# Will this change to a Trainium2 kernel pass its check?

The kernel runs 3 model parts in a row (opt, t5dec, granited) on the 8 cores of one Trainium2 chip. It is written with Tile and Bass and kept as a source tree under src/, which a build step joins into one file. The check builds it, runs it in the instruction-level simulator with the race detector on, and compares the outputs with a reference. The source before the change passes.

## The change

~~~diff
--- a/src/common/vectors.py
+++ b/src/common/vectors.py
@@ -1,10 +1,10 @@
 from src.common.consts import boot, const
 from src.common.kit import BF16, F32, G, J, P
 class ByFeature:
-    def __init__(self, kit, vectors):
-        self.kit, self.count = kit, {name: v.shape[0] for name, v in vectors.items()}
+    def __init__(self, kit, name, vectors, ring):
+        self.kit, self.name, self.count = kit, name, {name: v.shape[0] for name, v in vectors.items()}
         self.rows = J * sum(self.count.values())
-        self.raw = kit.arena.tile("row", [self.rows, 4 * P], BF16, 1)
+        self.raw = kit.arena.place(f"raw_{name}", kit.arena.plan[ring][0], [self.rows, 4 * P], BF16)
         at = 0
         for name, v in vectors.items():
             n = J * self.count[name]
@@ -16,7 +16,7 @@
         cols = self.raw[:].rearrange("n (p g) -> n g p", g=G)
         for g in range(G):
             kit.nc.tensor.transpose(ps[:, g * rows : (g + 1) * rows], cols[:, g, :], kit.ident[:rows, :rows])
-        out = const(kit, "v_features", [P, rows // J, J * G], F32)
+        out = const(kit, f"v_{self.name}", [P, rows // J, J * G], F32)
         kit.nc.vector.tensor_copy(out=out[:].rearrange("p n (j g) -> p (n j) g", g=G), in_=ps[:, : G * rows].rearrange("p (g n) -> p n g", g=G))
         at, parts = 0, {}
         for name, n in self.count.items():
--- a/src/opt/chain.py
+++ b/src/opt/chain.py
@@ -8,15 +8,17 @@
 from src.opt.config import CHUNKS, EPS, LAYERS, SCALE
 class Opt:
     def __init__(self, kit):
-        self.kit, self.xs, self.v, self.done, self.result = kit, None, None, Counter(), {}
+        self.kit, self.xs, self.v, self.done, self.result = kit, None, {}, Counter(), {}
         self.stage = Counter()
         self.hids = Permits(2)
     def own_tokens(self):
-        yield from self.kit.stream.need("optxown")
-        yield lambda: self.done[0, "projected"] > 0
+        yield from self.kit.stream.need("optown")
         self.xs = intake.own_tokens(self.kit)
     def take_vectors(self, v):
-        kit, self.v = self.kit, v
+        kit = self.kit
+        self.v |= v
+        if "b_q" not in v:
+            return
         b = const(kit, "o_bq8", [P, LAYERS, 2], F32)
         kit.nc.vector.tensor_scalar(out=b[:], in0=v["b_q"], scalar1=SCALE, scalar2=None, op0=ALU.mult)
         v["b_q"] = b
@@ -32,7 +34,6 @@
         return (yield from residual.share(self.kit, CHUNK, h, c))
     def added(self, c, l, step, bias, m, name):
         kit, tiles = self.kit, range(m.shape[1])
-        yield lambda: self.xs is not None
         new = residual.own(kit, CHUNK, 2 * c + step)
         residual.add_bias(kit, CHUNK, self.xs[c], self.v[bias][:, l, :], new)
         reads = [m, *kit.stream.tiles[name]]
@@ -42,10 +43,11 @@
     def chain(self, c):
         kit, s, done = self.kit, self.kit.stream, self.done
         for l in range(LAYERS):
-            if l:
+            if l or c:
+                yield lambda: self.xs is not None
                 h = yield from self.normed(c, l, "g_a", "b_a")
             else:
-                h = yield from intake.normed(kit, c, lambda: self.v and (self.v["g_a"][:, 0, :], self.v["b_a"][:, 0, :]))
+                h = yield from intake.normed(kit, lambda: (self.v["g_a"][:, 0, :], self.v["b_a"][:, 0, :]))
             yield lambda: l == 0 or done[l - 1, "attended"] == CHUNKS
             if c == 0:
                 self.cache = attention.Cache(kit)
--- a/src/opt/intake.py
+++ b/src/opt/intake.py
@@ -5,25 +5,19 @@
 from src.common.weave import Soon
 from src.opt.config import CHUNKS, EPS
 OWN = CHUNKS * CHUNK.n
-STAGED = [("row", 0), ("t_ck", 0), ("t_cv", 0)]
-def rows(kit, c):
-    ring, k = STAGED[c]
-    tile = kit.arena.place(f"x_rows{c}", kit.arena.plan[ring][k], [P, D], BF16)
-    src = kit.ins["opt_x"][c * P : (c + 1) * P, :]
-    kit.stream.fill(tile, [(tile[:, a : a + D // 2], src[:, a : a + D // 2]) for a in (0, D // 2)])
+WARM = 36
+def first_rows(kit):
+    tile = kit.arena.place("x_rows", kit.arena.plan["t_ck"][0], [P, D], BF16)
+    kit.stream.fill(tile, [(tile[:, a : a + D // 2], kit.ins["opt_x"][:P, a : a + D // 2]) for a in (0, D // 2)])
     return tile
 def own_rows(kit):
     raw = kit.arena.place("x_raw", kit.arena.plan["o_hid"][0], [OWN, D], BF16)
     x, pid = kit.ins["opt_x"], kit.nc.sync.partition_id()
     spans = [(0, FIRST, 0), (FIRST, CHUNK.n - FIRST, CORES * FIRST)] + [(c * CHUNK.n, CHUNK.n, c * P) for c in (1, 2)]
-    for at, own, first in spans:
-        kit.nc.sync.dma_start(out=raw[at : at + own, :], in_=x[bass.ds(pid * own + first, own), :])
+    kit.stream.fill(raw, [(raw[at : at + own, :], x[bass.ds(pid * own + first, own), :]) for at, own, first in spans])
     return raw
-def plan(kit, *names):
-    for n in names:
-        kit.stream.plan(f"optx{n}", 0, lambda n=n: own_rows(kit) if n == "own" else rows(kit, n))
 def own_tokens(kit):
-    raw, ps, out = kit.stream.get("optxown"), kit.arena.turn(), []
+    raw, ps, out = kit.stream.get("optown"), kit.arena.turn(), []
     for k, cols in enumerate(by_feature(raw[:])):
         kit.flip(ps[:, k * OWN : (k + 1) * OWN], cols)
     turned = ps[:, : 16 * OWN].rearrange("p (k c i) -> p c k i", c=CHUNKS, i=CHUNK.n)
@@ -32,20 +26,24 @@
         kit.nc.vector.tensor_copy(out=CHUNK.grid(x[:]), in_=turned[:, c])
         out.append(x)
     return out
-def normed(kit, c, gain_bias):
-    nc, out = kit.nc, kit.boxes.full(c)
-    yield from kit.stream.need(f"optx{c}")
-    x = kit.stream.get(f"optx{c}")
+def warm(kit):
+    acc = kit.arena.acc()
+    for n in range(WARM):
+        kit.nc.tensor.matmul(acc[:, :P], lhsT=kit.ident[:], rhs=kit.ident[:], start=True, stop=True)
+def normed(kit, gain_bias):
+    nc, out = kit.nc, kit.boxes.full(0)
+    yield from kit.stream.need("optx")
+    x = kit.stream.get("optx")
     norm.rows(kit, x[:], EPS)
     yield Soon(5.5)
-    yield lambda: gain_bias() is not None
+    warm(kit)
     gain, bias = gain_bias()
-    order, cols, slots = kit.ident if c else kit.order_0, by_feature(x[:]), CHUNK.slots(out)
+    cols, slots = by_feature(x[:]), CHUNK.slots(out)
     for first in range(0, len(cols), 4):
         acc, tiles = kit.arena.acc(), range(first, first + 4)
         parts = [acc[:, (k - first) * P : (k - first + 1) * P] for k in tiles]
         for k, part in zip(tiles, parts):
-            kit.mm(part, cols[k], order[:])
+            kit.mm(part, cols[k], kit.order_0[:])
         for k, part in zip(tiles, parts):
             g, b = gain[:, k : k + 1], bias[:, k : k + 1]
             if first % 8:
--- a/src/opt/weights.py
+++ b/src/opt/weights.py
@@ -1,17 +1,18 @@
 from src.common import vectors
 from src.common.kit import G, J, P
-def features(kit):
-    return {n: kit.ins["opt_" + n] for n in ("g_a", "b_a", "b_o", "g_m", "b_m", "b_down")}
+FIRST_VECTORS = ("g_a", "b_a")
+def features(kit, first):
+    return {n: kit.ins["opt_" + n] for n in (FIRST_VECTORS if first else ("b_o", "g_m", "b_m", "b_down"))}
 def biases(kit):
-    i = kit.ins
-    rows = [i["opt_" + n].rearrange("l (a p) -> (l a) p", p=P) for n in ("b_q", "b_k", "b_v")]
-    parts = [vectors.interleaved(kit, "b_up", i["opt_b_up"]), vectors.transposed(kit, "b_qkv", rows)]
-    yield [next(p) for p in parts]
-    up, cols = [next(p) for p in parts]
-    v = {"b_up": up}
-    for n, name in enumerate(("b_q", "b_k", "b_v")):
-        v[name] = cols[:, 4 * n : 4 * n + 4].rearrange("p (l a) -> p l a", a=2)
-    yield v
+    rows = [kit.ins["opt_" + n].rearrange("l (a p) -> (l a) p", p=P) for n in ("b_q", "b_k", "b_v")]
+    part = vectors.transposed(kit, "b_qkv", rows)
+    yield next(part)
+    cols = next(part)
+    yield {n: cols[:, 4 * a : 4 * a + 4].rearrange("p (l a) -> p l a", a=2) for a, n in enumerate(("b_q", "b_k", "b_v"))}
+def hidden_biases(kit):
+    part = vectors.interleaved(kit, "b_up", kit.ins["opt_b_up"])
+    yield next(part)
+    yield {"b_up": next(part)}
 def by_feature(w):
     return w.rearrange("(j p g) n -> p j (g n)", j=J, g=G)
 def square(kit, w):
--- a/src/schedule.py
+++ b/src/schedule.py
@@ -37,7 +37,7 @@
     def __init__(self, kit):
         self.kit = kit
         consts.identity(kit)
-        self.features = ByFeature(kit, opt_weights.features(kit) | t5_weights.features(kit))
+        self.features = ByFeature(kit, "first", opt_weights.features(kit, True), "n_sq")
         self.biases = opt_weights.biases(kit)
         next(self.biases)
         consts.make(kit)
@@ -46,12 +46,10 @@
         self.loads()
     def loads(self):
         kit = self.kit
-        intake.plan(kit, 0)
-        opt_weights.plan_attention(kit, 0, "vk")
-        intake.plan(kit, "own", 1)
-        opt_weights.plan_attention(kit, 0, "q")
-        intake.plan(kit, 2)
-        opt_weights.plan_attention(kit, 0, "o")
+        kit.stream.plan("optx", 0, lambda: intake.first_rows(kit))
+        opt_weights.plan_attention(kit, 0, "v")
+        kit.stream.plan("optown", 0, lambda: intake.own_rows(kit))
+        opt_weights.plan_attention(kit, 0, "kqo")
         opt_weights.plan_up(kit, 0)
         kit.stream.plan("slower", 0, kit.stream.slower)
         t5_weights.plan_source_weights(kit)
@@ -73,13 +71,19 @@
         for c in (1, 2):
             w.add(lambda c=c: CHUNKS + self.opt.stage[c], self.opt.chain(c))
         w.add(LATE, self.turn_vectors())
-        w.add(LATE, self.opt.own_tokens())
+        w.add(CHUNKS - 1, self.opt.own_tokens())
         w.add(LATE, self.outputs())
         w.run()
     def turn_vectors(self):
-        self.vectors = self.features.turn()
-        yield
-        self.opt.take_vectors(self.vectors | next(self.biases))
+        kit = self.kit
+        yield 1.9
+        self.opt.take_vectors(self.features.turn() | next(self.biases))
+        features = ByFeature(kit, "features", opt_weights.features(kit, False) | t5_weights.features(kit), "row")
+        biases = opt_weights.hidden_biases(kit)
+        next(biases)
+        yield 12.0
+        self.vectors = features.turn()
+        self.opt.take_vectors(self.vectors | next(biases))
     def prepare(self):
         kit = self.kit
         yield lambda: self.opt.done[0, "projected"] == 3
~~~

## Review

The diff moves raw vector tiles onto other placements and hands the copies of the own-token rows to stream.fill. This read asks how src/schedule.py orders loads, tasks and the stream before the change.

~~~text
$ cat -n src/schedule.py | sed -n '1,80p'
1	from contextlib import ExitStack
2	from concourse import mybir
3	from src.common import collect, consts
4	from src.common.arena import Arena
5	from src.common.exchange import Exchange
6	from src.common.groups import CHUNK, FIRST
7	from src.common.kit import CORES, TABLES, P, Kit
8	from src.common.mailbox import Mailboxes
9	from src.common.pipeline import Pipeline
10	from src.common.stream import Stream
11	from src.common.vectors import ByFeature
12	from src.common.weave import Permits, Weaver
13	from src.granited import weights as granite_weights
14	from src.granited.layer import Granite
15	from src.layout import plan
16	from src.opt import intake
17	from src.opt import weights as opt_weights
18	from src.opt.chain import Opt
19	from src.t5dec import weights as t5_weights
20	from src.t5dec.layer import Layer as T5
21	SENDS = 60
22	E = mybir.EngineType
23	BY_HAND = {E.PE, E.Activation, E.DVE, E.Pool}
24	LOADS, CRITICAL, CHUNKS, SOURCE, KEYS, LATE = 0, 1, 10, 15, 16, 20
25	def run(tc, ins, outs):
26	    kit = Kit(tc, ins, outs)
27	    with ExitStack() as stack:
28	        kit.arena = Arena(kit, stack, plan())
29	        kit.boxes = Mailboxes(kit)
30	        kit.exchange = Exchange(kit, stack, kit.boxes.all, SENDS)
31	        kit.weaver, kit.stream, kit.pipeline = Weaver(kit), Stream(kit), Pipeline(kit)
32	        kit.rows, kit.scores = Permits(len(kit.arena.plan["row"])), Permits(2)
33	        stack.enter_context(tc.manual_schedule(engines=BY_HAND))
34	        kit.nc.scalar.preload_act_table_set(TABLES)
35	        Program(kit).run()
36	class Program:
37	    def __init__(self, kit):
38	        self.kit = kit
39	        consts.identity(kit)
40	        self.features = ByFeature(kit, opt_weights.features(kit) | t5_weights.features(kit))
41	        self.biases = opt_weights.biases(kit)
42	        next(self.biases)
43	        consts.make(kit)
44	        consts.masks(kit)
45	        self.opt = Opt(kit)
46	        self.loads()
47	    def loads(self):
48	        kit = self.kit
49	        intake.plan(kit, 0)
50	        opt_weights.plan_attention(kit, 0, "vk")
51	        intake.plan(kit, "own", 1)
52	        opt_weights.plan_attention(kit, 0, "q")
53	        intake.plan(kit, 2)
54	        opt_weights.plan_attention(kit, 0, "o")
55	        opt_weights.plan_up(kit, 0)
56	        kit.stream.plan("slower", 0, kit.stream.slower)
57	        t5_weights.plan_source_weights(kit)
58	        t5_weights.plan_source(kit, 0)
59	        opt_weights.plan_down(kit, 0)
60	        opt_weights.plan_attention(kit, 1, "vkqo")
61	        t5_weights.plan_source(kit, 1)
62	        opt_weights.plan_up(kit, 1)
63	        opt_weights.plan_down(kit, 1)
64	        for q in (2, 3):
65	            t5_weights.plan_source(kit, q)
66	        t5_weights.plan_layer(kit)
67	        granite_weights.plan(kit)
68	    def run(self):
69	        kit, w = self.kit, self.kit.weaver
70	        w.add(LOADS, kit.stream.loader())
71	        w.add(CRITICAL, self.critical())
72	        w.add(SOURCE, self.prepare())
73	        for c in (1, 2):
74	            w.add(lambda c=c: CHUNKS + self.opt.stage[c], self.opt.chain(c))
75	        w.add(LATE, self.turn_vectors())
76	        w.add(LATE, self.opt.own_tokens())
77	        w.add(LATE, self.outputs())
78	        w.run()
79	    def turn_vectors(self):
80	        self.vectors = self.features.turn()
~~~

The loads, the weaver tasks and their priorities were shown, with the row permits at line 32 equal to the length of plan row. This read asks how the rest of the program uses the vectors.

~~~text
$ cat -n src/schedule.py | sed -n '79,150p'
79	    def turn_vectors(self):
80	        self.vectors = self.features.turn()
81	        yield
82	        self.opt.take_vectors(self.vectors | next(self.biases))
83	    def prepare(self):
84	        kit = self.kit
85	        yield lambda: self.opt.done[0, "projected"] == 3
86	        self.t5 = T5(kit, self.vectors)
87	        kit.weaver.add(LATE, self.late_constants())
88	        yield
89	        yield from self.t5.mem.task()
90	    def late_constants(self):
91	        yield 60.0
92	        granite = Granite(self.kit, self.vectors["granite"][:, 0, :])
93	        yield 20.0
94	        granite.make()
95	        self.granite = granite
96	        self.kit.weaver.add(KEYS, self.granite.keys())
97	    def critical(self):
98	        kit, opt = self.kit, self.opt
99	        yield from opt.chain(0)
100	        self.x0 = collect.rounded(kit, CHUNK, opt.result[0], 0)
101	        x = yield from self.t5.task(self.x0, self.leave_attention)
102	        self.x1 = collect.rounded(kit, CHUNK, x, 1)
103	        yield lambda: self.late is not None
104	        kit.stream.extend(kit.arena.plan["w_rest"])
105	        kit.weaver.add(KEYS, self.t5_rows())
106	        yield from self.granite.task(CHUNK.grid(self.x1[:])[:, :, :FIRST], kit.outs[2][:, :])
107	    def leave_attention(self):
108	        assert self.opt.done[1, "attended"] == 3
109	        self.kit.stream.extend(self.kit.arena.plan["w_attention"])
110	    def spans(self, y, box):
111	        n = CORES * FIRST
112	        return [(0, FIRST, y[:n, :], box[:n, :]), (FIRST, CHUNK.n - FIRST, y[n:P, :], box[n:, :])]
113	    def t5_rows(self):
114	        box = self.kit.boxes.out_tiles[1]
115	        yield from collect.send(self.kit, CHUNK, self.x1, self.spans(self.kit.outs[1], box), lambda: self.granite.layer == 0)
116	        yield 8.0
117	        self.granite.own(box[: CORES * FIRST, :])
118	    late = granite = None
119	    def outputs(self):
120	        kit, opt, box, y0 = self.kit, self.opt, self.kit.boxes, self.kit.outs[0]
121	        yield lambda: 0 in opt.result
122	        yield from collect.send(kit, CHUNK, self.x0, self.spans(y0, box.out_tiles[0]))
123	        yield lambda: len(opt.result) == 3
124	        self.late = [collect.rounded(kit, CHUNK, opt.result[c], 1 + c) for c in (1, 2)]
125	        for c in (1, 2):
126	            span = (0, CHUNK.n, y0[c * P : (c + 1) * P, :], box.rows_tiles[c][:])
127	            used, lulls = kit.exchange.used, kit.lulls
128	            lull = lambda: kit.exchange.used > used + 2 and kit.lulls > lulls
129	            yield from collect.send(kit, CHUNK, self.late[c - 1], [span], lull, lambda: kit.exchange.arrived)
~~~

The changed loads rely on the stream object built at schedule line 31. This read asks how a planned load is issued, on which queues, and what need and get wait for.

~~~text
$ cat -n src/common/stream.py | sed -n '1,80p'
1	import math
2	from src.common.kit import BF16, P
3	SLOT = 4096
4	PARTS = 4
5	class Stream:
6	    def __init__(self, kit):
7	        self.kit = kit
8	        self.offsets = kit.arena.plan["w"]
9	        self.open, self.held, self.views, self.tiles, self.due = list(range(len(self.offsets))), {}, {}, {}, {}
10	        self.lanes = [kit.tc.alloc_semaphore(f"lane{n}") for n in range(3)]
11	        self.loads, self.clock, self.queue = 0, 0.0, []
12	        self.run, self.pace = 512, 3.6
13	        self.stores, self.finished = [], False
14	    def plan(self, name, slots, load):
15	        self.queue.append((name, slots, load))
16	    def slower(self):
17	        self.lanes, self.run, self.pace = self.lanes[:2], 256, 4.8
18	    def loader(self):
19	        while self.queue:
20	            name, slots, load = self.queue.pop(0)
21	            if slots:
22	                yield lambda: len(self.open) >= slots
23	            self.name, self.tiles[name] = name, []
24	            self.views[name] = load()
25	            self.due[name] = self.clock
26	            yield
27	        self.finished = True
28	        for out, box in self.stores:
29	            self.kit.nc.sync.dma_start(out=out, in_=box)
30	    def store(self, out, box):
31	        if self.finished:
32	            self.kit.nc.sync.dma_start(out=out, in_=box)
33	        else:
34	            self.stores.append((out, box))
35	    def need(self, *names):
36	        yield lambda: all(n in self.views for n in names)
37	        yield max(0.0, max(self.due[n] for n in names) - self.kit.weaver.now)
38	    def get(self, name):
39	        return self.views[name]
40	    def free(self, *names):
41	        for n in names:
42	            self.open += self.held.pop(n)
43	            del self.views[n]
44	    def extend(self, offsets):
45	        self.open += range(len(self.offsets), len(self.offsets) + len(offsets))
46	        self.offsets = self.offsets + offsets
47	    def slot(self):
48	        k = self.open.pop(0)
49	        self.held.setdefault(self.name, []).append(k)
50	        self.tiles[self.name].append(self.kit.arena.place(f"w{k}", self.offsets[k], [P, SLOT], BF16))
51	        return self.tiles[self.name][-1]
52	    def fill(self, tile, moves):
53	        sync = self.kit.nc.sync
54	        lane = self.lanes[self.loads % len(self.lanes)]
55	        self.loads += 1
56	        size = sum(math.prod(src.shape) for _, src in moves) / (P * SLOT)
57	        self.clock = max(self.clock, self.kit.weaver.now) + self.pace * size
58	        with self.kit.tc.tile_critical(name=f"load{self.loads}", done={(lane, 16 * len(moves)): [tile]}):
59	            for out, src in moves:
60	                sync.dma_start(out=out, in_=src).then_inc(lane, 16)
61	    def flat(self, src):
62	        n, tile = src.shape[1], self.slot()
63	        ways = max(1, min(4, n // self.run))
64	        runs = [t.rearrange("p (r n) -> p r n", n=n if ways == 1 else self.run) for t in (tile[:, :n], src)]
65	        self.fill(tile, [[r[:, a::ways, :] for r in runs] for a in range(ways)])
66	        return tile[:, :n]
67	    def blocks(self, src):
68	        _, a, n = src.shape
69	        tile = self.slot()
70	        view = tile[:, : a * n].rearrange("p (a n) -> p a n", n=n)
71	        runs = [(at, min(at + self.run, n)) for at in range(0, n, self.run)]
72	        step = a if len(runs) > 1 else -(-a // PARTS)
73	        self.fill(tile, [[t[:, b : b + step, at:end] for t in (view, src)] for at, end in runs for b in range(0, a, step)])
74	        return view
~~~

Program.run adds tasks to the weaver at schedule lines 70 to 77, and the change yields floats and predicates to it. This read asks how the weaver treats each kind of yield.

~~~text
$ cat -n src/common/weave.py | sed -n '1,80p'
1	class Soon(float):
2	    pass
3	class Task:
4	    def __init__(self, gen, rank):
5	        self.gen, self.rank, self.ready, self.cond, self.soon = gen, rank, 0.0, None, False
6	    def runnable(self):
7	        return self.cond is None or self.cond()
8	class Weaver:
9	    def __init__(self, kit):
10	        self.kit, self.now, self.tasks = kit, 0.0, []
11	    def add(self, rank, gen):
12	        task = Task(gen, rank if callable(rank) else lambda: rank)
13	        task.ready = self.now
14	        self.tasks.append(task)
15	    def pick(self):
16	        able = [t for t in self.tasks if t.runnable()]
17	        assert able, f"at {self.now:.0f} us every task waits for another"
18	        self.now = max(self.now, min(t.ready for t in able))
19	        return min((t for t in able if t.ready <= self.now), key=lambda t: (not t.soon, t.rank()))
20	    def run(self):
21	        while self.tasks:
22	            task = self.pick()
23	            before = self.kit.pe
24	            try:
25	                item = next(task.gen)
26	            except StopIteration:
27	                self.tasks.remove(task)
28	                item = None
29	            self.now += self.kit.pe - before
30	            task.soon = isinstance(item, Soon)
31	            task.cond, task.ready = (item, self.now) if callable(item) else (None, self.now + (item or 0.0))
32	class Permits:
33	    def __init__(self, n):
34	        self.open = list(range(n))
35	    def free(self):
36	        return bool(self.open)
37	    def take(self):
38	        return self.open.pop(0)
39	    def give(self, k):
40	        self.open.append(k)
~~~

The schedule showed chain(0) on the critical path and chains 1 and 2 at a lower rank. This read asks, in src/opt/chain.py, where self.v, self.xs and the hid tiles are used and under which conditions.

~~~text
$ cat -n src/opt/chain.py | sed -n '1,80p'
1	from collections import Counter
2	from src.common import norm, residual
3	from src.common.consts import const
4	from src.common.groups import CHUNK
5	from src.common.kit import ALU, BF16, F32, P
6	from src.common.weave import Permits
7	from src.opt import attention, ffn, intake, weights
8	from src.opt.config import CHUNKS, EPS, LAYERS, SCALE
9	class Opt:
10	    def __init__(self, kit):
11	        self.kit, self.xs, self.v, self.done, self.result = kit, None, None, Counter(), {}
12	        self.stage = Counter()
13	        self.hids = Permits(2)
14	    def own_tokens(self):
15	        yield from self.kit.stream.need("optxown")
16	        yield lambda: self.done[0, "projected"] > 0
17	        self.xs = intake.own_tokens(self.kit)
18	    def take_vectors(self, v):
19	        kit, self.v = self.kit, v
20	        b = const(kit, "o_bq8", [P, LAYERS, 2], F32)
21	        kit.nc.vector.tensor_scalar(out=b[:], in0=v["b_q"], scalar1=SCALE, scalar2=None, op0=ALU.mult)
22	        v["b_q"] = b
23	    def passed(self, l, *names):
24	        for n in names:
25	            self.done[l, n] += 1
26	            if self.done[l, n] == CHUNKS:
27	                self.kit.stream.free(f"opt{l}{n}")
28	    def normed(self, c, l, gain, bias):
29	        h = self.kit.arena.tile("h_own", [P, CHUNK.width], BF16, c)
30	        pair = lambda: (self.v[gain][:, l, :], self.v[bias][:, l, :])
31	        yield from norm.layer_norm(self.kit, CHUNK, self.xs[c][:], pair, EPS, h[:], c)
32	        return (yield from residual.share(self.kit, CHUNK, h, c))
33	    def added(self, c, l, step, bias, m, name):
34	        kit, tiles = self.kit, range(m.shape[1])
35	        yield lambda: self.xs is not None
36	        new = residual.own(kit, CHUNK, 2 * c + step)
37	        residual.add_bias(kit, CHUNK, self.xs[c], self.v[bias][:, l, :], new)
38	        reads = [m, *kit.stream.tiles[name]]
39	        rows = yield from residual.send_sums(kit, CHUNK, [m[:, a, :] for a in tiles], kit.stream.get(name), reads, c)
40	        self.stage[c] += 1
41	        self.xs[c] = residual.fold(kit, CHUNK, rows, new, new)
42	    def chain(self, c):
43	        kit, s, done = self.kit, self.kit.stream, self.done
44	        for l in range(LAYERS):
45	            if l:
46	                h = yield from self.normed(c, l, "g_a", "b_a")
47	            else:
48	                h = yield from intake.normed(kit, c, lambda: self.v and (self.v["g_a"][:, 0, :], self.v["b_a"][:, 0, :]))
49	            yield lambda: l == 0 or done[l - 1, "attended"] == CHUNKS
50	            if c == 0:
51	                self.cache = attention.Cache(kit)
52	            names = [f"opt{l}{n}" for n in "qkv"]
53	            yield from s.need(*names)
54	            bias = {n: self.v[n][:, l, :] for n in ("b_q", "b_k", "b_v")}
55	            q = yield from attention.project(kit, h, c, [s.get(n) for n in names], bias, self.cache)
56	            done[l, "projected"] += 1
57	            self.passed(l, *"qkv")
58	            yield lambda: done[l, "projected"] > c
59	            mix = yield from attention.mix(kit, q, c, self.cache)
60	            done[l, "attended"] += 1
61	            yield from s.need(f"opt{l}o")
62	            yield from self.added(c, l, 1, "b_o", mix, f"opt{l}o")
63	            self.passed(l, "o")
64	            h = yield from self.normed(c, l, "g_m", "b_m")
65	            yield from s.need(f"opt{l}up")
66	            yield self.hids.free
67	            slot = self.hids.take()
68	            hid = yield from ffn.hidden(kit, h, s.get(f"opt{l}up"), self.v["b_up"][:, l, :], slot)
69	            self.passed(l, "up")
70	            yield from s.need(f"opt{l}down")
71	            yield from self.added(c, l, 0, "b_down", hid, f"opt{l}down")
72	            self.hids.give(slot)
73	            self.passed(l, "down")
74	        self.result[c] = self.xs[c]
~~~

The diff gives plan names such as n_sq, row and o_hid. This grep asks which lines over src name those rings, where raw_first, raw_features, x_rows and x_raw are placed.

~~~text
$ grep -rnE '"(n_sq|row|t_ck|t_cv|o_hid|boot)"|plan\[|STAGED|kit\.rows' src
src/schedule.py:32:        kit.rows, kit.scores = Permits(len(kit.arena.plan["row"])), Permits(2)
src/schedule.py:104:        kit.stream.extend(kit.arena.plan["w_rest"])
src/schedule.py:109:        self.kit.stream.extend(self.kit.arena.plan["w_attention"])
src/common/norm.py:18:    sq = kit.arena.tile("n_sq", [P, grp.width], F32)
src/common/norm.py:24:    squares = arena.place("n_squares", arena.plan["n_sq"][0], [P, D], BF16)
src/common/arena.py:17:        offsets = self.plan[ring]
src/common/stream.py:8:        self.offsets = kit.arena.plan["w"]
src/common/consts.py:7:    units = arena.plan["const"]
src/common/consts.py:14:    return kit.arena.tile("boot", [rows, width], dtype)
src/common/vectors.py:7:        self.raw = kit.arena.tile("row", [self.rows, 4 * P], BF16, 1)
src/common/collect.py:8:    yield kit.rows.free
src/common/collect.py:9:    slot = kit.rows.take()
src/common/collect.py:10:    rows = arena.tile("row", [grp.n, 2048], BF16, slot)
src/common/collect.py:25:    kit.rows.give(slot)
src/common/residual.py:8:    yield kit.rows.free
src/common/residual.py:9:    k = kit.rows.take()
src/common/residual.py:10:    y = arena.tile("row", [grp.total, 2048], BF16, k)
src/common/residual.py:18:    kit.rows.give(k)
src/t5dec/plan.py:2:    ("t_ck", 4096, 1),
src/t5dec/plan.py:3:    ("t_cv", 4096, 1),
src/t5dec/memory.py:7:        self.k = kit.arena.tile("t_ck", [P, 2, CORES * P], BF16)
src/t5dec/memory.py:8:        self.v = kit.arena.tile("t_cv", [P, CORES, COLS], BF16)
src/t5dec/memory.py:35:                yield kit.rows.free
src/t5dec/memory.py:36:                slot = kit.rows.take()
src/t5dec/memory.py:37:                mem = kit.arena.tile("row", [P, KT, P], BF16, slot)
src/t5dec/memory.py:42:                kit.rows.give(slot)
src/layout.py:10:    ("row", 4 * KB, 2),
src/layout.py:12:    ("n_sq", KB, 2),
src/layout.py:21:        plan[name] = [base + k * size for k in range(slots)]
src/layout.py:34:    stack(out, later, [("boot", KB // 2, 9)])
src/opt/intake.py:8:STAGED = [("row", 0), ("t_ck", 0), ("t_cv", 0)]
src/opt/intake.py:10:    ring, k = STAGED[c]
src/opt/intake.py:11:    tile = kit.arena.place(f"x_rows{c}", kit.arena.plan[ring][k], [P, D], BF16)
src/opt/intake.py:16:    raw = kit.arena.place("x_raw", kit.arena.plan["o_hid"][0], [OWN, D], BF16)
src/opt/plan.py:11:    ("o_hid", 2048, 2),
src/opt/ffn.py:8:    hid = arena.tile("o_hid", [P, HT, P], BF16, slot)
~~~

The grep showed n_squares at plan n_sq[0], the same offset as raw_first, with row shared by permits. Hazards: raw_first against n_squares, order 1.8 us against the 1.9 yield; raw_features on row 0; KeyError of self.v. This read asks what norm.rows writes and where.

~~~text
$ cat -n src/common/norm.py | sed -n '1,70p'
1	from src.common.kit import ACT, ALU, BF16, D, F32, P, X
2	from src.common.weave import Soon
3	def means(kit, grp, parts, k):
4	    nc, arena, n = kit.nc, kit.arena, grp.n
5	    part = arena.tile("n_part", [P, len(parts) * n], F32, k)
6	    for a, t in enumerate(parts):
7	        nc.vector.tensor_reduce(out=part[:, a * n : (a + 1) * n], in_=t.rearrange("p (k i) -> p i k", i=n), axis=X, op=ALU.add)
8	    yield Soon(2.5)
9	    ps = arena.acc()
10	    kit.mm(ps[:, : len(parts) * n], kit.mean[:], part[:])
11	    return ps[:, : len(parts) * n]
12	def inv_root(kit, var, eps):
13	    t = kit.arena.tile("n_stat", [P, var.shape[1]], F32)
14	    kit.nc.scalar.activation(out=t[:], in_=var, func=ACT.Ln, bias=kit.eps[eps][: var.shape[0], :])
15	    kit.nc.scalar.activation(out=t[:], in_=t[:], func=ACT.Exp, scale=-0.5)
16	    return t[:]
17	def square(kit, grp, x):
18	    sq = kit.arena.tile("n_sq", [P, grp.width], F32)
19	    kit.nc.scalar.activation(out=sq[:], in_=x, func=ACT.Square)
20	    return sq[:]
21	def rows(kit, x, eps):
22	    nc, arena = kit.nc, kit.arena
23	    st = arena.tile("n_stat", [P, 4], F32)
24	    squares = arena.place("n_squares", arena.plan["n_sq"][0], [P, D], BF16)
25	    nc.scalar.activation(out=squares[:], in_=x, func=ACT.Square, accum_out=st[:, 1:2])
26	    nc.vector.tensor_reduce(out=st[:, 0:1], in_=x, axis=X, op=ALU.add)
27	    nc.vector.tensor_scalar(out=st[:, :2], in0=st[:, :2], scalar1=1.0 / D, scalar2=None, op0=ALU.mult)
28	    mean = st[:, 0:1]
29	    nc.vector.tensor_tensor(out=st[:, 2:3], in0=mean, in1=mean, op=ALU.mult)
30	    nc.vector.tensor_tensor(out=st[:, 2:3], in0=st[:, 1:2], in1=st[:, 2:3], op=ALU.subtract)
31	    nc.vector.tensor_scalar(out=st[:, 2:3], in0=st[:, 2:3], scalar1=0.0, scalar2=None, op0=ALU.max)
32	    rstd = inv_root(kit, st[:, 2:3], eps)
33	    nc.vector.tensor_scalar(out=st[:, 3:4], in0=mean, scalar1=rstd, scalar2=-1.0, op0=ALU.mult, op1=ALU.mult)
34	    most = 1280
35	    nc.vector.tensor_scalar(out=x[:, :most], in0=x[:, :most], scalar1=mean, scalar2=rstd, op0=ALU.subtract, op1=ALU.mult)
36	    nc.scalar.activation(out=x[:, most:], in_=x[:, most:], func=ACT.Identity, scale=rstd, bias=st[:, 3:4])
37	def layer_norm(kit, grp, x, gain_bias, eps, out, k):
38	    nc, arena, n = kit.nc, kit.arena, grp.n
39	    ps = yield from means(kit, grp, [x, square(kit, grp, x)], k)
40	    gain, bias = gain_bias()
41	    st = arena.tile("n_stat", [P, 2 * n], F32)
42	    nc.vector.tensor_copy(out=st[:], in_=ps)
43	    var = arena.tile("n_stat", [P, n], F32)
44	    nc.vector.tensor_tensor(out=var[:], in0=st[:, :n], in1=st[:, :n], op=ALU.mult)
45	    nc.vector.tensor_tensor(out=var[:], in0=st[:, n:], in1=var[:], op=ALU.subtract)
46	    nc.vector.tensor_scalar(out=var[:], in0=var[:], scalar1=0.0, scalar2=None, op0=ALU.max)
47	    rstd = inv_root(kit, var[:], eps)
48	    t = arena.tile("n_t", [P, grp.width], F32)
49	    grid = grp.grid(t[:])
50	    nc.vector.tensor_tensor(out=grid, in0=grp.grid(x), in1=grp.over_k(st[:, :n]), op=ALU.subtract)
51	    nc.vector.tensor_tensor(out=grid, in0=grid, in1=grp.over_k(rstd), op=ALU.mult)
52	    nc.vector.tensor_tensor(out=grid, in0=grid, in1=grp.over_i(gain), op=ALU.mult)
53	    nc.vector.tensor_tensor(out=grp.grid(out), in0=grid, in1=grp.over_i(bias), op=ALU.add)
54	def rms_norm(kit, grp, x, gain, eps, out, k):
55	    nc = kit.nc
56	    ps = yield from means(kit, grp, [square(kit, grp, x)], k)
57	    rstd = inv_root(kit, ps, eps)
58	    t = kit.arena.tile("n_t", [P, grp.width], F32)
59	    nc.vector.tensor_tensor(out=grp.grid(t[:]), in0=grp.grid(x), in1=grp.over_i(gain), op=ALU.mult)
60	    nc.vector.tensor_tensor(out=grp.grid(out), in0=grp.grid(t[:]), in1=grp.over_k(rstd), op=ALU.mult)
~~~

Hazards now: row slot 0, b_o or self.vectors asked for too early. This read asks when row tiles are taken.

~~~text
$ cat -n src/common/residual.py | sed -n '1,60p'
1	from src.common.exchange import ROWS
2	from src.common.kit import ALU, BF16, F32, P, by_feature
3	from src.common.weave import Soon
4	SCATTER = 11.0
5	GATHER = 14.0
6	def send_sums(kit, grp, m, w, reads, c=0):
7	    arena = kit.arena
8	    yield kit.rows.free
9	    k = kit.rows.take()
10	    y = arena.tile("row", [grp.total, 2048], BF16, k)
11	    for n in range(4):
12	        cols = slice(n * 512, (n + 1) * 512)
13	        kit.pipeline.bank([(a, b[:, cols]) for a, b in zip(m, w)], y[:, cols], y, reads)
14	        if n < 3:
15	            yield Soon(0.0)
16	    rows = kit.boxes.rows(c)
17	    kit.exchange.scatter(rows, y[:], ROWS)
18	    kit.rows.give(k)
19	    yield Soon(SCATTER)
20	    return rows
21	def share(kit, grp, h, c=0):
22	    full = kit.boxes.full(c)
23	    kit.exchange.gather(full, h[:])
24	    yield GATHER
25	    return full
26	def fold(kit, grp, rows, x, new):
27	    ps = kit.arena.acc()
28	    for a, cols in enumerate(by_feature(rows)):
29	        kit.mm(ps[:, a * grp.n : (a + 1) * grp.n], cols, kit.pick[:])
30	    kit.nc.vector.tensor_tensor(out=new[:], in0=ps[:, : grp.width], in1=x[:], op=ALU.add)
31	    return new
32	def own(kit, grp, k):
33	    return kit.arena.tile(f"x_own_{grp.name}", [P, grp.width], F32, k)
34	def add_bias(kit, grp, x, bias, out):
35	    kit.nc.vector.tensor_tensor(out=grp.grid(out[:]), in0=grp.grid(x[:]), in1=grp.over_i(bias), op=ALU.add)
36	    return out
~~~

Chain lines 54 to 61 project, mix and then ask for opt0o before b_o. This read asks which yields and PE work src/opt/attention.py puts between, to place self.v and self.vectors in time.

~~~text
$ cat -n src/opt/attention.py | sed -n '1,80p'
1	from src.common.attend import attend
2	from src.common.groups import CHUNK
3	from src.common.kit import ACT, ALU, BF16, P
4	from src.common.project import feature_major
5	from src.opt.config import COLS, SCALE
6	class Cache:
7	    def __init__(self, kit):
8	        self.k = kit.arena.tile("o_k", [P, 2, 384], BF16)
9	        self.v = kit.arena.tile("o_v", [P, 3, COLS], BF16)
10	def project(kit, h, c, w, bias, cache):
11	    nc, arena = kit.nc, kit.arena
12	    slots = CHUNK.slots(h)
13	    q = arena.tile("q", [P, 2, P], BF16, c)
14	    vt = arena.tile("o_vt", [P, 2, P], BF16, c)
15	    for name, mat in zip("vkq", (w[2], w[1], w[0])):
16	        acc = arena.acc()
17	        parts = [acc[:, a * P : (a + 1) * P] for a in range(2)]
18	        for a, part in enumerate(parts):
19	            feature_major(kit, CHUNK.tokens(part), mat, a * P, slots)
20	        for a, part in enumerate(parts):
21	            b = bias["b_" + name][:, a : a + 1]
22	            if name == "v":
23	                nc.vector.tensor_scalar(out=vt[:, a, :], in0=part, scalar1=b, scalar2=None, op0=ALU.add)
24	            else:
25	                out, scale = (q[:, a, :], SCALE) if name == "q" else (cache.k[:, a, c * P : (c + 1) * P], 1.0)
26	                nc.scalar.activation(out=out, in_=part, func=ACT.Identity, scale=scale, bias=b)
27	        yield
28	    tp = arena.turn()
29	    for a in range(2):
30	        kit.flip(tp[:, a * P : (a + 1) * P], vt[:, a, :])
31	    kit.evac(cache.v[:, c, :], tp[:, :COLS])
32	    yield 0.5
33	    return q
34	def mix(kit, q, c, cache):
35	    out = kit.arena.tile("mix", [P, 2, P], BF16, c)
36	    value = lambda j, head: cache.v[:, j, 64 * head : 64 * head + 64]
37	    yield kit.scores.free
38	    permit = kit.scores.take()
39	    yield from attend(kit, permit, q, cache.k, value, c + 1, kit.causal if c else kit.causal_0, out)
40	    kit.scores.give(permit)
41	    return out
~~~

Until slower is called, Stream.fill gives a load 3.6 us per P * SLOT elements, and the diff shows only part of src/opt/weights.py. This read asks how large the v, k, q and o loads are, for their due times.

~~~text
$ cat -n src/opt/weights.py | sed -n '1,60p'
1	from src.common import vectors
2	from src.common.kit import G, J, P
3	def features(kit):
4	    return {n: kit.ins["opt_" + n] for n in ("g_a", "b_a", "b_o", "g_m", "b_m", "b_down")}
5	def biases(kit):
6	    i = kit.ins
7	    rows = [i["opt_" + n].rearrange("l (a p) -> (l a) p", p=P) for n in ("b_q", "b_k", "b_v")]
8	    parts = [vectors.interleaved(kit, "b_up", i["opt_b_up"]), vectors.transposed(kit, "b_qkv", rows)]
9	    yield [next(p) for p in parts]
10	    up, cols = [next(p) for p in parts]
11	    v = {"b_up": up}
12	    for n, name in enumerate(("b_q", "b_k", "b_v")):
13	        v[name] = cols[:, 4 * n : 4 * n + 4].rearrange("p (l a) -> p l a", a=2)
14	    yield v
15	def by_feature(w):
16	    return w.rearrange("(j p g) n -> p j (g n)", j=J, g=G)
17	def square(kit, w):
18	    return kit.stream.blocks(by_feature(w)).rearrange("p j (g n) -> p (j g) n", g=G)
19	def output(kit, w):
20	    t = kit.stream.blocks(w.rearrange("(a p) n -> p a n", p=P))
21	    return [t[:, a, :] for a in range(2)]
22	def up(kit, l):
23	    src, out = by_feature(kit.ins["opt_w_up"][l]), []
24	    for j in range(J):
25	        t = kit.stream.flat(src[:, j, :])
26	        out += [t[:, g * 1024 : (g + 1) * 1024] for g in range(G)]
27	    return out
28	def down(kit, l):
29	    src, out = kit.ins["opt_w_down"][l].rearrange("(p j) n -> p j n", p=P), []
30	    for j in range(0, 8, 2):
31	        t = kit.stream.flat(src[:, j : j + 2, :].rearrange("p j n -> p (j n)"))
32	        out += [t[:, :2048], t[:, 2048:]]
33	    return out
34	def plan_attention(kit, l, names):
35	    for n in names:
36	        kind = output if n == "o" else square
37	        kit.stream.plan(f"opt{l}{n}", 1, lambda n=n, kind=kind: kind(kit, kit.ins["opt_w_" + n][l]))
38	def plan_up(kit, l):
39	    kit.stream.plan(f"opt{l}up", 4, lambda: up(kit, l))
40	def plan_down(kit, l):
41	    kit.stream.plan(f"opt{l}down", 4, lambda: down(kit, l))
~~~

New hazard: take_vectors merges v into self.v before v["b_q"] is replaced, so self.v may keep the unscaled bias. This grep asks for the senders, SCALE, and uses of b_q, over src.

~~~text
$ grep -rnE 'b_q|SCALE|SENDS|exchange\.(send|gather|scatter)|residual\.(share|send_sums)|collect\.send|send_sums\(|share\(' src
src/schedule.py:21:SENDS = 60
src/schedule.py:30:        kit.exchange = Exchange(kit, stack, kit.boxes.all, SENDS)
src/schedule.py:115:        yield from collect.send(self.kit, CHUNK, self.x1, self.spans(self.kit.outs[1], box), lambda: self.granite.layer == 0)
src/schedule.py:122:        yield from collect.send(kit, CHUNK, self.x0, self.spans(y0, box.out_tiles[0]))
src/schedule.py:129:            yield from collect.send(kit, CHUNK, self.late[c - 1], [span], lull, lambda: kit.exchange.arrived)
src/common/collect.py:23:        kit.exchange.gather(box, rows[first : first + n, :], "R i f -> S (R i) f", after and after())
src/common/residual.py:6:def send_sums(kit, grp, m, w, reads, c=0):
src/common/residual.py:17:    kit.exchange.scatter(rows, y[:], ROWS)
src/common/residual.py:21:def share(kit, grp, h, c=0):
src/common/residual.py:23:    kit.exchange.gather(full, h[:])
src/t5dec/self_attention.py:5:from src.t5dec.config import COLS, SCALE
src/t5dec/self_attention.py:15:            kit.nc.scalar.activation(out=out, in_=part, func=ACT.Copy, scale=SCALE)
src/t5dec/config.py:2:SCALE = 0.125
src/t5dec/layer.py:15:        return (yield from residual.share(self.kit, CHUNK, h))
src/t5dec/layer.py:20:        rows = yield from residual.send_sums(self.kit, CHUNK, [m[:, a, :] for a in range(len(w))], w, reads)
src/t5dec/cross_attention.py:7:from src.t5dec.config import COLS, SCALE, SOURCE
src/t5dec/cross_attention.py:16:    kit.nc.scalar.activation(out=q[:], in_=part, func=ACT.Copy, scale=SCALE)
src/opt/chain.py:8:from src.opt.config import CHUNKS, EPS, LAYERS, SCALE
src/opt/chain.py:21:        kit.nc.vector.tensor_scalar(out=b[:], in0=v["b_q"], scalar1=SCALE, scalar2=None, op0=ALU.mult)
src/opt/chain.py:22:        v["b_q"] = b
src/opt/chain.py:32:        return (yield from residual.share(self.kit, CHUNK, h, c))
src/opt/chain.py:39:        rows = yield from residual.send_sums(kit, CHUNK, [m[:, a, :] for a in tiles], kit.stream.get(name), reads, c)
src/opt/chain.py:54:            bias = {n: self.v[n][:, l, :] for n in ("b_q", "b_k", "b_v")}
src/opt/config.py:4:SCALE = 0.125
src/opt/attention.py:5:from src.opt.config import COLS, SCALE
src/opt/attention.py:25:                out, scale = (q[:, a, :], SCALE) if name == "q" else (cache.k[:, a, c * P : (c + 1) * P], 1.0)
src/opt/weights.py:7:    rows = [i["opt_" + n].rearrange("l (a p) -> (l a) p", p=P) for n in ("b_q", "b_k", "b_v")]
src/opt/weights.py:8:    parts = [vectors.interleaved(kit, "b_up", i["opt_b_up"]), vectors.transposed(kit, "b_qkv", rows)]
src/opt/weights.py:12:    for n, name in enumerate(("b_q", "b_k", "b_v")):
src/granited/layer.py:34:        self.arrived = self.kit.exchange.gather(box, mine)
src/granited/layer.py:36:    def share(self):
src/granited/layer.py:72:        return (yield from self.share())
src/granited/layer.py:93:            return (yield from self.share())
src/granited/residual.py:53:    kit.exchange.gather(rows, mine[:], "R b f -> S b (R f)")
src/shards.py:6:    "opt_b_q": (None, ALL),
~~~

With the change, the assignment of chain line 22 rebinds b_q in v alone, and both SCALE are 0.125. The b_q dictionary change now weighs most. Does the changed kernel give wrong outputs because b_q stays unscaled?

## Verdict

1. The change turns g_a, b_a and the q, k, v biases early, the other vectors later, and sends chunks 1 and 2 through residual.share at layer 0.
2. raw_first and n_squares share n_sq[0]. The loads put norm.rows at 1.8 us, the turn at 1.9. The transposes read nothing of n_squares, and neither they nor any PE work ahead of them waits for work behind its write, so a wait between the two tiles makes no cycle.
3. raw_features holds row slot 0. Its turn is due at 13.9; send_sums follows need("opt0o"), due 1.8 + 3.6 + 0.675 + 3 x 3.6 = 16.875. Chunks 1 and 2 come out of their gathers only after about 23 us, so the turn likely precedes every row tile, b_o and the T5 constructor.
4. Before, self.v was the dictionary v, so v["b_q"] = b put the scaled bias in self.v. Now self.v |= v copies the entries first and the assignment changes v alone. Chain line 54 reads self.v["b_q"], and attention line 26 applies SCALE 0.125 to the product but adds the bias unscaled: eight times too large. That likely exceeds the tolerance unless b_q is tiny; its size was not read.

Forecast: wrong values.

## The check

~~~text
tile_stack_opt_t5dec_granited.py: 44 modules, 1741 lines
Relative error of output 0 in the simulator: 3.975e-01
Relative error of output 1 in the simulator: 4.608e-01
Relative error of output 2 in the simulator: 4.504e-01
E   AssertionError: relative error 3.975047e-01 > 2e-2 in output 0
E   assert 0.3975046700572181 < 0.02
1 failed
~~~

## Finding the cause

The run answered that outputs are wrong: relative errors 0.3975, 0.4608 and 0.4504 against 2e-2, with no race or bad-read message. The verdict's candidate is the unscaled b_q. Does writing the scaled tile into self.v bring all three outputs back within 2e-2?

The message names output 0 with relative error 0.3975 against 2e-2, and outputs 1 and 2 with 0.4608 and 0.4504; T5 takes its input from OPT, and Granite takes its input from T5. In src/opt/chain.py take_vectors formerly bound self.v to the dictionary v, so v["b_q"] = b also changed self.v. The changed line self.v |= v copies the entries of v into another dictionary, so the later assignment to v["b_q"] leaves the raw bias in self.v. chain reads self.v["b_q"], and src/opt/attention.py line 26 computes the query as SCALE times the product plus that bias. With SCALE 0.125 the bias is eight times too large, in both layers and all three chunks.

~~~diff
--- a/src/opt/chain.py
+++ b/src/opt/chain.py
@@ -21,7 +21,7 @@
             return
         b = const(kit, "o_bq8", [P, LAYERS, 2], F32)
         kit.nc.vector.tensor_scalar(out=b[:], in0=v["b_q"], scalar1=SCALE, scalar2=None, op0=ALU.mult)
-        v["b_q"] = b
+        self.v["b_q"] = b
     def passed(self, l, *names):
         for n in names:
             self.done[l, n] += 1
~~~

The build and the run should finish as before, and all three outputs should come within 2e-2, since the query bias is scaled again. If an error near 0.4 remains, another of the changed orders or vectors is likely at fault.

~~~text
tile_stack_opt_t5dec_granited.py: 44 modules, 1741 lines
Relative error of output 0 in the simulator: 5.028e-03
Relative error of output 1 in the simulator: 6.655e-03
Relative error of output 2 in the simulator: 7.549e-03
1 passed
~~~

## Why

In src/opt/chain.py the changed take_vectors merges v into self.v with self.v |= v, and only afterwards stores the scaled tile o_bq8 with v["b_q"] = b. The two are now separate dictionaries, so self.v["b_q"] keeps the unscaled bias. The chain passes it to attention.project, where src/opt/attention.py lines 25 and 26 scale the query product by SCALE, 0.125, and add that bias eight times too large. The changed kernel gave relative errors of 0.3975, 0.4608 and 0.4504, and the assertion on output 0 names the limit 2e-2. Writing self.v["b_q"] = b, the one line altered, brought them to 5.028e-03, 6.655e-03 and 7.549e-03, and the check passed, which isolates the cause. In these runs the outputs held where the scaled b_q reached the dictionary that the chain reads, and failed where it reached only another one.

Read before the verdict: src/schedule.py:1-80, src/schedule.py:79-150, src/common/stream.py:1-80, src/common/weave.py:1-80, src/opt/chain.py:1-80, src/common/norm.py:1-70, src/common/residual.py:1-60, src/opt/attention.py:1-80, src/opt/weights.py:1-60.
